# Will this change to a Trainium2 kernel pass its check?

The kernel runs 3 model parts in a row (vith, minicpm2, bitnet) on the 8 cores of one Trainium2 chip. It is written with Tile and Bass and kept as a source tree under src/, which a build step joins into one file. The check builds it, runs it in the instruction-level simulator with the race detector on, and compares the outputs with a reference. The source before the change passes.

## The change

~~~diff
--- a/src/schedule.py
+++ b/src/schedule.py
@@ -15,7 +15,7 @@
     vectors.load(k)
     weave(k, "embed", embed.turn(k))
     for half in (V0, V1):
-        weave(k, f"v_first{half.name}", v_norms.first(k, half), (warm(k, 4, 2, 2), 0, 1))
+        weave(k, f"v_first{half.name}", v_norms.first(k, half), (warm(k, 4, 2, 3), 0, 1))
         v_norms.share(k, half)
     m_tables.load(k, k.nc.sync)
     b_tables.load(k, k.nc.sync)
@@ -33,9 +33,9 @@
     ready = {}
     attn = v_attention.cut(k, ready)
     q1, oproj0 = v_qkv.run(k, V1, "q", ready, every=5, late=True), v_oproj.run(k, V0, (*banks.PRODUCTS, banks.SUM), lambda: attn.count(("taken", 3)))
-    weave(k, "v_attn", attn.steps(), (q1, 0, 1), (stream.beside(7), 0, 1), (warm(k, banks.SUM, 4, 1), 4, 1), (by(5, oproj0), 7, 1))
+    weave(k, "v_attn", attn.steps(), (q1, 0, 1), (stream.beside(7), 0, 1), (warm(k, banks.SUM, 3, 1), 4, 1), (by(5, oproj0), 7, 1), (warm(k, 5, 3, 1), 7, 1))
     v_oproj.share(k, V0)
-    weave(k, "v_oproj1", v_oproj.run(k, V1, banks=banks.HIGH))
+    weave(k, "v_oproj1", v_oproj.run(k, V1, banks=banks.HIGH), (warm(k, banks.SUM, 5, 1), 0, 2))
     v_oproj.share(k, V1)
     keys = [(lo, min(60, lo + 8), (0, 1, 3, 4)[i % 4], i % 2 == 0) for i, lo in enumerate(range(0, 60, 8))]
     weave(k, "v_keys", b_cache.turns(k, keys[:6]))
~~~

## Review

The change alters warm arguments in src/schedule.py and adds two warm threads, one with bank 5 and one beside v_oproj1. Where is warm defined, and which lines of src/ name it or weave?

~~~text
$ grep -rnE '\bwarm\b|def weave|def by\b|\bbanks\.[A-Z]+|^[A-Z_]+ *=.*[0-9]' src
src/minicpm2/config.py:1:NAME = "minicpm2"
src/minicpm2/config.py:2:WIDTH = 1536
src/minicpm2/config.py:3:TILES = WIDTH // 128
src/minicpm2/config.py:4:TILE_OF = [*range(10), 0, 1]
src/minicpm2/config.py:5:HEADS = 3
src/minicpm2/config.py:6:DIM = 64
src/minicpm2/config.py:7:HIDDEN = 480
src/minicpm2/config.py:8:HID_STARTS = (0, 128, 256, 352)
src/minicpm2/config.py:9:HID_TILES = 4
src/minicpm2/config.py:10:SCALE = 0.125
src/minicpm2/config.py:11:DAMP = 0.194
src/minicpm2/config.py:12:TILE_SIZES = (96, 80, 80, 128, 128)
src/minicpm2/config.py:13:TILE_STARTS = (0, 96, 176, 256, 384)
src/minicpm2/config.py:14:PART_TILES = {"a": (0,), "b": (1, 2), "c": (3, 4)}
src/minicpm2/output.py:13:    yield from residual.add(k, k.sb[f"m_x{n}"][:, t, :], rs, banks.SUM, scale=DAMP, copy16=k.sb[f"m_y{n}"][:, t, :], keep=False)
src/minicpm2/plan.py:9:PARTS = (HEADS + 2) * DIM
src/minicpm2/plan.py:59:SPLITS = {"m_wgate": 4, "m_wup": 4, "m_wdown": 4, **{f"m_hid{p.name}": 2 for p in THIRDS}}
src/minicpm2/attention.py:4:OPERANDS = [("m_q01", "m_kq", slice(0, 64)), ("m_q01", "m_k2", slice(0, 128)), ("m_kq", "m_k2", slice(0, 128))]
src/minicpm2/qkv.py:4:OUT = ("m_q01", "m_kq")
src/minicpm2/qkv.py:5:AT = {"a": 0, "b": 96, "c": 0}
src/minicpm2/qkv.py:6:NARROW = (0, 1, 0, 1, 0, 1, 0)
src/minicpm2/qkv.py:7:WIDE = (3, 4, 5, 6, 7, 3, 4)
src/minicpm2/norms.py:20:def second(k, part, bank=banks.SUM):
src/schedule.py:3:from src.common.matmul import by, warm
src/schedule.py:18:        weave(k, f"v_first{half.name}", v_norms.first(k, half), (warm(k, 4, 2, 2), 0, 1))
src/schedule.py:23:    weave(k, "warm_start", warm(k, 4, 1, 5))
src/schedule.py:27:    weave(k, "warm_first", warm(k, 4, 1, 8))
src/schedule.py:31:    weave(k, "v_kv1", v_qkv.run(k, V1, "vk"), (stream.beside(4), 0, 1), (m_tables.turn(k, banks.TURNS), 0, 1), (b_tables.build(k), 1, 1))
src/schedule.py:35:    q1, oproj0 = v_qkv.run(k, V1, "q", ready, every=5, late=True), v_oproj.run(k, V0, (*banks.PRODUCTS, banks.SUM), lambda: attn.count(("taken", 3)))
src/schedule.py:36:    weave(k, "v_attn", attn.steps(), (q1, 0, 1), (stream.beside(7), 0, 1), (warm(k, banks.SUM, 4, 1), 4, 1), (by(5, oproj0), 7, 1))
src/schedule.py:38:    weave(k, "v_oproj1", v_oproj.run(k, V1, banks=banks.HIGH))
src/schedule.py:42:    weave(k, "v_norm0", v_norms.second(k, V0), (warm(k, 5, 3, 2), 0, 1))
src/schedule.py:44:    weave(k, "v_norm1", v_norms.second(k, V1), (b_cache.turns(k, keys[6:]), 1, 1), (warm(k, 5, 3, 2), 0, 1), (m_mlp.clear(k), 3, 1), (m_attention.clear(k), 3, 1))
src/schedule.py:46:    weave(k, "v_warm", warm(k, 5, 1, 7))
src/schedule.py:51:    weave(k, "v_up1", v_mlp.up(k, V1, banks=banks.HIGH[:2]), (stream.beside(3), 2, 1))
src/schedule.py:66:    weave(k, "m_qkva", warm(k, 2, 1, 8), (m_qkv.cut(k, A, m_qkv.WIDE).steps(), 0, 1), (qkv_b.steps(1), 0, 1), (m_norms.keep_input(k, A), 0, 1))
src/schedule.py:67:    weave(k, "m_attna", attn.steps(6), (qkv_b.steps(), 0, 1), (stream.beside(6, 2), 0, 1), (warm(k, 2, 6, 1), 0, 1))
src/schedule.py:70:    weave(k, "m_firstc", _v1_to_m(k), (attn.steps(2), 0, 2), (m_norms.keep_input(k, B), 3, 1), (warm(k, 0, 4, 1), 0, 1))
src/schedule.py:72:    weave(k, "m_norm2a", m_norms.second(k, A), (attn.steps(2), 0, 1), (m_norms.keep_input(k, C), 2, 1), (warm(k, 0, 4, 1), 0, 1))
src/schedule.py:74:    weave(k, "m_attnb", attn.steps(), (v_output.turn(k, V0, (2, 2)), 0, 1), (warm(k, 0, 3, 2), 0, 1))
(125 lines in all)
~~~

The grep showed that src/schedule.py line 3 imports warm and by from src/common/matmul.py, and that warm is used in many weave lines. How does warm write its bank, and what does each argument mean?

~~~text
$ cat -n src/common/matmul.py | sed -n '1,80p'
1	from src.common.section import wait
2	def pipeline(k, groups, banks, take, every=None, late=False, ahead={}, across=False):
3	    pe, free, filled, issued = k.nc.tensor, {}, [], 0
4	    def evacuate():
5	        while filled:
6	            g, ps, count = filled.pop(0)
7	            free[banks[g % len(banks)]] = take(g, ps, count)
8	    for g, (rows, cols, products) in enumerate(groups):
9	        if g in ahead:
10	            ahead[g]()
11	        bank = banks[g % len(banks)]
12	        if bank in free:
13	            wait(pe, *free[bank])
14	        ps = k.bank(bank, rows, cols * len(products))
15	        order = [(i, s) for i, steps in enumerate(products) for s in range(len(steps))]
16	        if across:
17	            order.sort(key=lambda x: (x[1], x[0]))
18	        for at, (i, s) in enumerate(order):
19	            lhsT, rhs = products[i][s]
20	            start, stop = (at == 0, at == len(order) - 1) if across else (s == 0, s == len(products[i]) - 1)
21	            mm = pe.matmul(ps[:, i * cols : (i + 1) * cols], lhsT=lhsT, rhs=rhs, start=start, stop=stop)
22	            issued += 1
23	            if every and issued % every == 0 and at < len(order) - 1:
24	                yield
25	        filled.append((g, ps, k.pe.mark(mm)))
26	        if not late:
27	            evacuate()
28	        yield
29	        evacuate()
30	def by(steps, stage):
31	    for i, _ in enumerate(stage):
32	        if i % steps == steps - 1:
33	            yield
34	def warm(k, bank, steps, count):
35	    for step in range(steps):
36	        for _ in range(count):
37	            mm = k.nc.tensor.matmul(k.bank(bank, 128, 512), lhsT=k.sb["ident"][:], rhs=k.sb["filler"][:], start=True, stop=True)
38	        k.pe.mark(mm)
39	        if step == steps - 1:
40	            k.finish(pe=[bank, "ident", "filler"])
41	        yield
~~~

Where are the bank names, the weave function and the psum allocation defined in src/, and which lines use them?

~~~text
$ grep -rnE 'HIGH|PRODUCTS|banks\.SUM|^SUM|TURNS|def (weave|thread|psum|ps|bank|tile)|psum|tile_thread|thread_' src/common
src/common/norm.py:62:def scale(k, tag, out, tiles_of, squared, bias=None, bank=banks.SUM):
src/common/section.py:33:def weave(k, name, main, *others):
src/common/arena.py:68:        self.banks = [nc.alloc_psum_tensor(f"bank{i}", [128, 512], F32) for i in range(8)]
src/common/banks.py:1:PRODUCTS = (0, 1)
src/common/banks.py:3:HIGH = (3, 4, 5, 6)
src/common/banks.py:4:SUM = 2
src/common/banks.py:7:TURNS = (6, 7)
src/common/attention.py:37:        ps = k.bank16(banks.TURNS[u % 2], 128, len(unit.starts) * unit.rows)
src/common/attention.py:40:        cut.mark(("turn", u), "pe", tr, banks.TURNS[u % 2], p[u % RING], "ident")
src/common/attention.py:42:        unit, bank = units[u], banks.TURNS[u % 2]
src/common/attention.py:50:        cut.mark(("mixed", u), "pe", mixes[u].products(banks.TURNS[u % 2]), banks.TURNS[u % 2], *mixes[u].reads)
src/common/attention.py:56:            cut.mark(("taken", u), "act", mixes[u].take(banks.TURNS[u % 2]), banks.TURNS[u % 2], mixes[u].out)
src/common/kernel.py:9:    def bank(self, i, rows, cols, row0=0, col0=0):
src/common/kernel.py:11:    def bank16(self, i, rows, cols, row0=0, col0=0):
~~~

The lines of src/common/matmul.py show that warm writes all 128 by 512 of its bank on nc.tensor with no wait of its own, then calls finish with bank, ident and filler. Banks are SUM 2, HIGH 3 to 6, PRODUCTS 0 and 1, TURNS 6 and 7. How does weave order its stages?

~~~text
$ cat -n src/common/section.py | sed -n '1,80p'
1	from contextlib import contextmanager
2	SETS = 3
3	class Line:
4	    def __init__(self, tc, name):
5	        self.sem, self.count = tc.alloc_semaphore(name), 0
6	    def mark(self, inst):
7	        inst.then_inc(self.sem, 1)
8	        self.count += 1
9	        return self.count
10	def wait(engine, line, count):
11	    if count:
12	        engine.wait_ge(line.sem, count)
13	class Lines:
14	    def __init__(self, tc):
15	        self.sets = [{n: Line(tc, f"{n}{i}") for n in ("pe", "act", "dve", "pool")} for i in range(SETS)]
16	        self.turn = 0
17	    def next(self):
18	        self.turn += 1
19	        lines = self.sets[self.turn % SETS]
20	        for line in lines.values():
21	            line.count = 0
22	        return lines
23	@contextmanager
24	def section(k, name):
25	    lines = k.lines.next()
26	    k.pe, k.act, k.dve, k.pool = (lines[n] for n in ("pe", "act", "dve", "pool"))
27	    k.done = {}
28	    with k.tc.tile_critical(name=name, done=k.done):
29	        yield
30	        for line in lines.values():
31	            if line.count:
32	                k.done.setdefault((line.sem, line.count), [])
33	def weave(k, name, main, *others):
34	    with section(k, name):
35	        for i, _ in enumerate(main):
36	            for stage, first, every in others:
37	                if i >= first and (i - first) % every == 0:
38	                    next(stage, None)
39	        for stage, _, _ in others:
40	            for _ in stage:
41	                pass
~~~

weave puts its stages in one tile_critical section with manual semaphores, advances each side stage by index, and drains the leftovers after the main stage. What do k.finish and k.bank do, and where are counts attached to memory?

~~~text
$ cat -n src/common/kernel.py | sed -n '1,70p'
1	from src.common.hw import BF16
2	from src.common.section import Lines
3	class Kernel:
4	    def __init__(self, tc, ins, outs, arena):
5	        self.tc, self.nc, self.ins, self.outs = tc, tc.nc, ins, outs
6	        self.sb, self.banks = arena, arena.banks
7	        self.lines = Lines(tc)
8	        self.dram = {}
9	    def bank(self, i, rows, cols, row0=0, col0=0):
10	        return self.banks[i][row0 : row0 + rows, col0 : col0 + cols]
11	    def bank16(self, i, rows, cols, row0=0, col0=0):
12	        view = self.banks[i][row0 : row0 + rows, :].bitcast(BF16)
13	        return view[:, col0 : col0 + cols]
14	    def finish(self, **used):
15	        for name, things in used.items():
16	            line = getattr(self, name)
17	            assert line.count, name
18	            self.used(line, line.count, *things)
19	    def used(self, line, count, *things):
20	        self.done.setdefault((line.sem, count), []).extend(x[:] for t in things for x in self.sb.tensors(t))
21	    def named(self, *aps):
22	        return [self.sb.name_of[ap.tensor.name] for ap in aps]
~~~

In the attention section, which banks do the score stages use, and when are exponentials, turns and mixed products read?

~~~text
$ cat -n src/common/attention.py | sed -n '1,80p'
1	from src.common import banks
2	from src.common.hw import ALU, FN, X
3	RING = 3
4	class Unit:
5	    def __init__(self, rows, keys, score, starts, store, reads, out):
6	        self.rows, self.keys, self.score, self.starts, self.store, self.reads, self.out = rows, keys, score, starts, store, reads, out
7	class Mix:
8	    def __init__(self, products, take, reads, out):
9	        self.products, self.take, self.reads, self.out = products, take, reads, out
10	def run(cut, units, p, stat, mixes, by_act):
11	    k = cut.k
12	    pe, dve, act, sb = k.nc.tensor, k.nc.vector, k.nc.scalar, k.sb
13	    n, pending = len(units), []
14	    def views(u):
15	        unit = units[u]
16	        return unit, sb[p[u % RING]][0 : unit.rows, :], sb[stat[u % RING]][0 : unit.rows, :]
17	    def score(u):
18	        bank = banks.SCORES[u % 3]
19	        cut.wait(pe, ("exp", u - 3))
20	        cut.mark(("score", u), "pe", units[u].score(k.bank(bank, units[u].rows, units[u].keys)), bank, *units[u].reads)
21	    def peak(u):
22	        unit, w, st = views(u)
23	        bank = banks.SCORES[u % 3]
24	        ps = k.bank(bank, unit.rows, unit.keys)
25	        cut.wait(dve, ("score", u))
26	        cut.mark(("peak", u), "dve", dve.reduce_max(st[:, 0:1], ps, axis=X, negate=True), bank, stat[u % RING])
27	        cut.wait(act, ("peak", u), ("turn", u - RING))
28	        exp = act.activation(w[:, 0 : unit.keys], ps, FN.Exp, bias=st[:, 0:1], accum_out=st[:, 1:2])
29	        cut.mark(("exp", u), "act", exp, bank, p[u % RING], stat[u % RING])
30	    def turn(u):
31	        unit, w, st = views(u)
32	        cut.wait(dve, ("exp", u))
33	        cut.mark(("sum", u), "dve", dve.reciprocal(st[:, 2:3], st[:, 1:2]), stat[u % RING])
34	        cut.wait(dve, ("sum", u))
35	        cut.mark(("norm", u), "dve", dve.tensor_scalar(w[:, 0 : unit.keys], w[:, 0 : unit.keys], st[:, 2:3], None, op0=ALU.mult), stat[u % RING], p[u % RING])
36	        cut.wait(pe, ("free", u % 2), ("norm", u))
37	        ps = k.bank16(banks.TURNS[u % 2], 128, len(unit.starts) * unit.rows)
38	        for c, at in enumerate(unit.starts):
39	            tr = pe.transpose(ps[:, c * unit.rows : (c + 1) * unit.rows], w[:, at : at + 128], sb["ident"][0 : unit.rows, 0 : unit.rows])
40	        cut.mark(("turn", u), "pe", tr, banks.TURNS[u % 2], p[u % RING], "ident")
41	    def store(u):
42	        unit, bank = units[u], banks.TURNS[u % 2]
43	        src = k.bank16(bank, 128, len(unit.starts) * unit.rows).rearrange("p (c n) -> p c n", n=unit.rows)
44	        name, engine, copy = ("act", act, act.copy) if by_act(u) else ("dve", dve, dve.tensor_copy)
45	        cut.wait(engine, ("turn", u))
46	        cut.mark(("stored", u), name, copy(unit.store, src), bank, unit.out)
47	        cut.marks["free", u % 2] = cut.marks["stored", u]
48	    def mix(u):
49	        cut.wait(pe, ("stored", u - 1), ("stored", u))
50	        cut.mark(("mixed", u), "pe", mixes[u].products(banks.TURNS[u % 2]), banks.TURNS[u % 2], *mixes[u].reads)
51	        pending.append(u)
52	    def take_mixes():
53	        while pending:
54	            u = pending.pop(0)
55	            cut.wait(act, ("mixed", u))
56	            cut.mark(("taken", u), "act", mixes[u].take(banks.TURNS[u % 2]), banks.TURNS[u % 2], mixes[u].out)
57	            cut.marks["free", u % 2] = cut.marks["taken", u]
58	    def have(u):
59	        return 0 <= u < n and units[u] is not None
60	    cut.flush = take_mixes
61	    if have(0):
62	        score(0)
63	    for step in range(n + 2):
64	        if have(step + 1):
65	            score(step + 1)
66	        if have(step):
67	            peak(step)
68	        take_mixes()
69	        yield
70	        if have(step - 1):
71	            turn(step - 1)
72	        if have(step - 2):
73	            store(step - 2)
74	            if step - 2 in mixes:
75	                mix(step - 2)
~~~

finish lists the tensors in k.done under a semaphore and its current count, and attention.run scores unit u into banks.SCORES[u % 3], with take_mixes before each yield. Which banks is SCORES?

~~~text
$ grep -rnE . src/common/banks.py
1:PRODUCTS = (0, 1)
2:WIDE = (0, 1, 3, 4)
3:HIGH = (3, 4, 5, 6)
4:SUM = 2
5:LN_STAT = 7
6:SCORES = (3, 4, 5)
7:TURNS = (6, 7)
8:B_QKV, B_OPROJ = 0, 7
9:B_ROPE = (0, 1)
10:B_KEYS, B_ROWS, B_BACK = (2, 3), (4, 5), (6, 7)
11:B_MIX = (7, 5)
12:B_GATE, B_UP, B_HID = 4, 5, 6
13:B_DOWN = 7
~~~

Where do the vision files define the attention cut, its units, and the q and oproj runs?

~~~text
$ grep -rnE '^(def|from|[A-Z])|Unit\(|Mix\(|banks|pipeline|wait\(|units|k\.finish|k\.used|attention\.|yield' src/siglip
grep: src/siglip: No such file or directory
~~~

SCORES is banks 3, 4 and 5, so the added warm(k, 5, 3, 1) writes a score bank, and the path src/siglip does not exist. In which files of src/ are the vision cut, its units and the q and oproj runs?

~~~text
$ grep -rnE 'Unit\(|attention\.run|as v_|import.* v_|class Cut|def (cut|ident|turn_|tensors)|Mix\(|flush|\("filler|"filler"|pipeline\(' src
src/minicpm2/attention.py:32:    return attention.Mix(products, take, ["m_v", f"m_pt{n}"], out)
src/minicpm2/attention.py:33:def cut(k, parts, gap=0):
src/minicpm2/attention.py:41:                units.append(attention.Unit(rows, at + rows, _score(k, j, at, rows), TILE_STARTS[0 : i + 1], store, [*OPERANDS[j][0:2], "ident", "causal"], out))
src/minicpm2/attention.py:44:    return Cut(k, lambda c: attention.run(c, units, p, stat, mixes, by_act=lambda u: u % 2 == 0))
src/minicpm2/qkv.py:63:def cut(k, part, banks=NARROW):
src/schedule.py:7:from src.vith import attention as v_attention, embed, mlp as v_mlp, norms as v_norms, oproj as v_oproj, output as v_output, qkv as v_qkv
src/common/partial.py:14:    yield from pipeline(k, groups, banks, take, every, late, across=True)
src/common/arena.py:71:    def tensors(self, thing):
src/common/cut.py:3:class Cut:
src/common/cut.py:5:        self.k, self.marks, self.uses, self.flush = k, {}, {}, lambda: None
src/common/cut.py:20:        self.flush()
src/common/consts.py:10:    ("filler", (128, 512), BF16, "start", "end"),
src/common/consts.py:20:    g.memset(sb["filler"][:], 0.0)
src/common/attention.py:60:    cut.flush = take_mixes
src/common/matmul.py:2:def pipeline(k, groups, banks, take, every=None, late=False, ahead={}, across=False):
src/common/matmul.py:37:            mm = k.nc.tensor.matmul(k.bank(bank, 128, 512), lhsT=k.sb["ident"][:], rhs=k.sb["filler"][:], start=True, stop=True)
src/common/matmul.py:40:            k.finish(pe=[bank, "ident", "filler"])
src/vith/mlp.py:21:    yield from pipeline(k, groups, banks, take)
src/vith/attention.py:22:    return attention.Mix(products, take, ["v_v", f"v_pt{n}"], f"v_mix{n}")
src/vith/attention.py:23:def cut(k, ready):
src/vith/attention.py:30:                units.append(attention.Unit(128, TOKENS, _score(k, part, j, part.first + i * 128, ready), range(0, TOKENS, 128), store, ["v_q", "v_k"], out))
src/vith/attention.py:33:    return Cut(k, lambda c: attention.run(c, units, p, stat, mixes, by_act=lambda u: u % 2 == 0))
src/vith/qkv.py:30:    def turn_values():
src/vith/qkv.py:42:    yield from pipeline(k, groups, PRODUCTS, take, every, late, ahead)
src/bitnet/scores.py:39:    def turn_back(self):
~~~

Vision units are made in src/vith/attention.py line 30, with TOKENS keys each, and the cut comes from src/common/cut.py. How many units are in the list, what engine work does _score issue, and in which units are the Mix entries?

~~~text
$ cat -n src/vith/attention.py | sed -n '1,40p'
1	from src.common import attention
2	from src.common.cut import Cut
3	from src.common.hw import TOKENS
4	from src.common.parts import HALVES, V1
5	from src.common.section import wait
6	from src.vith.config import DIM, HEADS
7	def _score(k, part, j, at, ready):
8	    def go(ps):
9	        if part is V1:
10	            wait(k.nc.tensor, k.dve, ready["q", j])
11	        return k.nc.tensor.matmul(ps, lhsT=k.sb["v_q"][:, j, at : at + 128], rhs=k.sb["v_k"][:, j, :], start=True, stop=True)
12	    return go
13	def _mix(k, part, j):
14	    sb, pe, n = k.sb, k.nc.tensor, part.name
15	    def products(bank):
16	        ps = k.bank(bank, DIM, part.count)
17	        for c in range(4):
18	            mm = pe.matmul(ps, lhsT=sb["v_v"][:, c, j * DIM : (j + 1) * DIM], rhs=sb[f"v_pt{n}"][:, j, c, :], start=c == 0, stop=c == 3)
19	        return mm
20	    def take(bank):
21	        return k.nc.scalar.copy(sb[f"v_mix{n}"][0:DIM, j, :], k.bank(bank, DIM, part.count))
22	    return attention.Mix(products, take, ["v_v", f"v_pt{n}"], f"v_mix{n}")
23	def cut(k, ready):
24	    units, mixes = [], {}
25	    for part in HALVES:
26	        for j in range(HEADS):
27	            for i in range(2):
28	                out = f"v_pt{part.name}"
29	                store = k.sb[out][:, j, :, i * 128 : (i + 1) * 128]
30	                units.append(attention.Unit(128, TOKENS, _score(k, part, j, part.first + i * 128, ready), range(0, TOKENS, 128), store, ["v_q", "v_k"], out))
31	            mixes[len(units) - 1] = _mix(k, part, j)
32	    p, stat = [f"v_p{i}" for i in range(attention.RING)], [f"v_stat{i}" for i in range(attention.RING)]
33	    return Cut(k, lambda c: attention.run(c, units, p, stat, mixes, by_act=lambda u: u % 2 == 0))
~~~

The lines did not print HEADS; units hold 2 per head per half, with a Mix on the second, and bank 5 takes units 2, 5 and on. In the output product, which engines empty its banks and which finish line names bank 2?

~~~text
$ cat -n src/vith/oproj.py | sed -n '1,60p'
1	from src.common import exchange, partial
2	from src.common.banks import PRODUCTS
3	from src.common.section import wait
4	from src.vith.config import HEADS, TILES
5	def run(k, part, banks=PRODUCTS, mixed=lambda: 0, late=False):
6	    sb, n = k.sb, part.name
7	    wait(k.nc.tensor, k.act, mixed())
8	    yield from partial.project(
9	        k, part, sb[f"v_part{n}"][:], range(TILES),
10	        lambda s, m: sb["v_wo"][:, s, m * 128 : (m + 1) * 128], lambda s: sb[f"v_mix{n}"][:, s, :],
11	        HEADS, banks, ["v_wo", f"v_mix{n}"], late=late,
12	    )
13	def share(k, part):
14	    exchange.swap(k, k.sb[f"v_rs{part.name}"][:], k.sb[f"v_part{part.name}"][:])
~~~

The vision output product delegates to partial.project with the banks given, and waits on k.act for the mixed count. What do src/common/partial.py and src/common/cut.py finish and mark for those banks?

~~~text
$ grep -rnE '^HEADS =|^TOKENS =|def (project|take|steps|count|mark|finish|turn_done|__init__)\(|self\.(uses|marks|flush|body|go)|k\.finish\(.*\bbanks\b|\*banks|in enumerate\(banks|yield from pipeline|return \[.*(banks|tensor)|k\.(act|dve), k\.|yield$|for _ in' src/common
src/common/parts.py:3:    def __init__(self, name, slot, width, first):
src/common/norm.py:40:    k.finish(pe=[banks.LN_STAT, "ones", *k.named(x16)], dve=[banks.LN_STAT, f"nm_xg_{tag}", *k.named(x, gain)], act=[f"nm_sq_{tag}", f"nm_xg_{tag}"])
src/common/norm.py:41:    yield
src/common/norm.py:60:    yield
src/common/norm.py:72:    wait(nc.vector, k.dve, k.dve.count)
src/common/norm.py:80:    yield
src/common/partial.py:3:def project(k, part, out, tiles, lhs, rhs, steps, banks, reads, every=None, late=False):
src/common/partial.py:9:    def take(g, ps, v):
src/common/partial.py:14:    yield from pipeline(k, groups, banks, take, every, late, across=True)
src/common/partial.py:15:    k.finish(pe=[*banks, *reads], dve=[*banks, *k.named(out)], act=[*banks, *k.named(out)])
src/common/section.py:4:    def __init__(self, tc, name):
src/common/section.py:6:    def mark(self, inst):
src/common/section.py:14:    def __init__(self, tc):
src/common/section.py:26:    k.pe, k.act, k.dve, k.pool = (lines[n] for n in ("pe", "act", "dve", "pool"))
src/common/section.py:29:        yield
src/common/section.py:40:            for _ in stage:
src/common/arena.py:41:    def __init__(self, pieces):
src/common/arena.py:51:    def __init__(self, nc, entries, splits, stages):
src/common/arena.py:73:            return [self.banks[thing]]
src/common/cut.py:4:    def __init__(self, k, body):
src/common/cut.py:5:        self.k, self.marks, self.uses, self.flush = k, {}, {}, lambda: None
src/common/cut.py:6:        self.body, self.over = body(self), False
src/common/cut.py:7:    def mark(self, key, engine, inst, *used):
src/common/cut.py:9:        self.marks[key] = line, line.mark(inst)
src/common/cut.py:11:            self.uses[engine, thing] = line.count
src/common/cut.py:15:            if key in self.marks:
src/common/cut.py:16:                wait(engine, *self.marks[key])
src/common/cut.py:17:    def count(self, key):
src/common/cut.py:18:        return self.marks[key][1]
src/common/cut.py:20:        self.flush()
src/common/cut.py:21:        for (engine, thing), count in self.uses.items():
src/common/cut.py:23:        self.marks, self.uses = {}, {}
src/common/cut.py:24:    def steps(self, n=None):
src/common/cut.py:26:            if next(self.body, _END) is _END:
src/common/cut.py:30:            yield
src/common/stream.py:5:    def __init__(self, name, src, stage, view=lambda t: t[:], cut=1, piece=0):
src/common/stream.py:21:    def __init__(self, k, loads, stages):
src/common/stream.py:41:        for _ in range(count):
src/common/stream.py:48:            yield
src/common/stream.py:51:            for _ in range(min(each, count)):
(58 lines in all)
~~~

src/common/partial.py line 15 finishes the banks for pe, dve and act, and HIGH holds banks 3 to 6. The vision HEADS, the body of project and Cut.mark in full were not shown. Does the changed kernel pass the check?

## Verdict

1. The change lengthens idle matmuls on bank 4, takes one step from those on bank 2, and adds idle matmuls on bank 5 in v_attn from index 7 and on bank 2 in v_oproj1. warm itself adds no wait (src/common/matmul.py 34-41).
2. Bank 5 is SCORES[2], for each unit u with u % 3 == 2. The vision HEADS was not printed; the wait on ("taken", 3) for the V0 product fits 2 heads, so likely 8 units, the last on bank 5 being unit 5. Its readers are peak(5) and exp(5). Step 6 issues turn(5) after its yield, and turn(5) waits on norm(5), which follows sum(5) and exp(5), which follows peak(5). The added matmuls come after the yield of step 7, behind turn(5) on nc.tensor. Closed if HEADS is 2; with 3 heads unit 8 would race.
3. Bank 2 in v_attn: the old steps fell at indices 4 to 7, the new at 4 to 6, on the same engine as the output product.
4. Bank 2 in v_oproj1: the product there uses banks 3 to 6. The earlier product reports bank 2 for pe, dve and act (partial.py 15), so entry to the critical section likely waits on its readers; the library's side was not read.
5. Counts: mark returns the current count of k.pe, so added marks shift later waits with them. warm finishes at its own last mark. warm itself adds no wait.
6. The weightiest risk, bank 5, comes out ordered.

Forecast: passes.

## The check

~~~text
tile_stack_vith_minicpm2_bitnet.py: 51 modules, 1853 lines
Relative error of output 0 in the simulator: 3.357e-03
Relative error of output 1 in the simulator: 3.805e-03
Relative error of output 2 in the simulator: 6.495e-03
1 passed
~~~

## What the pass rests on

The changed kernel passed, with relative errors of 3.357e-03, 3.805e-03 and 6.495e-03; the output does not show what ordered bank 5. This patch moves the start index of the bank 5 warm stage from 7 to 5 and leaves the rest. Does the check then report an access to bank 5 that nothing orders?

Start index 7 places the idle matmuls on bank 5 behind turn(5) on nc.tensor, whose wait on norm(5) covers exp(5) and peak(5), the readers of the scores of unit 5 in that bank. With start index 5 the first idle matmul comes after the yield of step 5, before turn(5). The score matmul issued ahead of it, score(6), waits for exp(3) and, if unit 6 is of V1, for its query (src/vith/attention.py 9-10), not for peak(5) or exp(5). The matmul can then write bank 5 while nc.vector or nc.scalar still has to read it, so the race detector should report the write against those reads.

~~~diff
--- a/src/schedule.py
+++ b/src/schedule.py
@@ -33,7 +33,7 @@
     ready = {}
     attn = v_attention.cut(k, ready)
     q1, oproj0 = v_qkv.run(k, V1, "q", ready, every=5, late=True), v_oproj.run(k, V0, (*banks.PRODUCTS, banks.SUM), lambda: attn.count(("taken", 3)))
-    weave(k, "v_attn", attn.steps(), (q1, 0, 1), (stream.beside(7), 0, 1), (warm(k, banks.SUM, 3, 1), 4, 1), (by(5, oproj0), 7, 1), (warm(k, 5, 3, 1), 7, 1))
+    weave(k, "v_attn", attn.steps(), (q1, 0, 1), (stream.beside(7), 0, 1), (warm(k, banks.SUM, 3, 1), 4, 1), (by(5, oproj0), 7, 1), (warm(k, 5, 3, 1), 5, 1))
     v_oproj.share(k, V0)
     weave(k, "v_oproj1", v_oproj.run(k, V1, banks=banks.HIGH), (warm(k, banks.SUM, 5, 1), 0, 2))
     v_oproj.share(k, V1)
~~~

The check should fail with PsumBankConflict on bank 5, in the v_attn section: the idle matmul on nc.tensor against the read of the scores of unit 5 by nc.vector or nc.scalar.

~~~text
tile_stack_vith_minicpm2_bitnet.py: 51 modules, 1853 lines
E   concourse.bass_interp.WorkerRaceCondition: Worker process crashed during simulation: 1 (exit code 1), 2 (exit code 1), 3 (exit code 1), 4 (exit code 1), 5 (exit code 1), 6 (exit code 1), 7 (exit code 1), 8 (exit code 1)
E   Worker 1 raised bass_rust.PsumBankConflict: PSUM bank conflict (core 0): PE WRITE(bank5) and the earlier DVE READ(bank5) both use PSUM bank 5, partitions 0-31, and nothing orders them: the earlier instruction is DVE instruction #50 and engine PE is only synchronized with DVE instructions through #49. Two engines may not access one 2048-byte PSUM bank within the same 32-partition quadrant at the same time, reads included and whether or not their bytes overlap (here partitions 0-127 on DVE and 0-127 on PE): the bank is one single-ported RAM per partition and the hardware does not arbitrate. On trn2 the NEFF runs to completion and NRT reports TRAINIUM_NC_ERROR_TYPE_PSUM_COLLISION (NRT_EXEC_COMPLETED_WITH_ERR, code 1004), a colliding read can return corrupted data and a colliding Activation or DVE write is mostly dropped; measured for every pairing of a PE write, an Activation read or write and a DVE read or write in one block, clean across quadrants and across banks. Order the two with a semaphore wait, or put them on different banks. (neuron-cc's scheduler fences such pairs, in a p
E   Prior Instruction I-929 : DVE TensorReduce wait:S[pe0]>=18 out=[dt.float32@timed_kernel/v_stat2_149_set:[[4, 128], [1, 1]]] in=[dt.float32@bank5_set:[[512, 128], [1, 512]]] op=AluOpType.max axis=AxisListType.X negate=True  update:S[dve0]++1 layer=timed_kernel
E   Current Instruction I-936 :  PE Matmult out=[dt.float32@bank5_set:[[512, 128], [1, 512]]] in=[dt.bfloat16@timed_kernel/filler_99_set:[[512, 128], [1, 512]], dt.bfloat16@timed_kernel/ident_94_set:[[128, 128], [1, 128]]] start_tensor_calc=True stop_tensor_calc=True tile_size=(128, 128) tile_position=(0, 0)  update:S[pe0]++1 layer=timed_kernel
E   Prior READ AP: PhysicalAccessPattern(ap=[[512, 128], [1, 512]], offset=0, dtype=dt.float32, dynamic_ap_info=None, memref='bank5', memsetref='bank5_set', shape_register=None, bass_ap=None)
E   Current WRITE AP: PhysicalAccessPattern(ap=[[512, 128], [1, 512]], offset=0, dtype=dt.float32, dynamic_ap_info=None, memref='bank5', memsetref='bank5_set', shape_register=None, bass_ap=None)
E   Prior Instruction Traceback:
E     File "test_sim_stack_vith_minicpm2_bitnet.py", line 1161, in test_tile_stack_vith_minicpm2_bitnet
E       _rtest()
E     File "test_sim_stack_vith_minicpm2_bitnet.py", line 867, in test_tile_stack_vith_minicpm2_bitnet
E       _ret = tile_stack_vith_minicpm2_bitnet_kernel(tc, ins, outs)
E     File "src/main.py:20, in tile_stack_vith_minicpm2_bitnet_kernel
E       schedule__run(k, common_stream__Stream(k, vith_plan__LOADS + bitnet_plan__KEYS + minicpm2_plan__LOADS + bitnet_plan__LOADS, schedule__STAGES))
E     File "src/schedule.py:145, in schedule__run
E       schedule___vith(k, stream)
E     File "src/schedule.py:36, in schedule___vith
E       common_section__weave(k, "v_attn", attn.steps(), (q1, 0, 1), (stream.beside(7), 0, 1), (common_matmul__warm(k, common_banks__SUM, 3, 1), 4, 1), (common_matmul__by(5, oproj0), 7, 1), (common_matmul__warm(k, 5, 3, 1), 5, 1))
E     File "src/common/section.py:35, in common_section__weave
E       for i, _ in enumerate(main):
E     File "src/common/cut.py:26, in steps
E       if next(self.body, common_cut___END) is common_cut___END:
E     File "src/common/attention.py:67, in common_attention__run
E       peak(step)
E     File "src/common/attention.py:26, in peak
E       cut.mark(("peak", u), "dve", dve.reduce_max(st[:, 0:1], ps, axis=common_hw__X, negate=True), bank, stat[u % common_attention__RING])
E   Current Instruction Traceback:
E     File "test_sim_stack_vith_minicpm2_bitnet.py", line 1161, in test_tile_stack_vith_minicpm2_bitnet
E       _rtest()
E     File "test_sim_stack_vith_minicpm2_bitnet.py", line 867, in test_tile_stack_vith_minicpm2_bitnet
E       _ret = tile_stack_vith_minicpm2_bitnet_kernel(tc, ins, outs)
E     File "src/main.py:20, in tile_stack_vith_minicpm2_bitnet_kernel
E       schedule__run(k, common_stream__Stream(k, vith_plan__LOADS + bitnet_plan__KEYS + minicpm2_plan__LOADS + bitnet_plan__LOADS, schedule__STAGES))
E     File "src/schedule.py:145, in schedule__run
E       schedule___vith(k, stream)
E     File "src/schedule.py:36, in schedule___vith
E       common_section__weave(k, "v_attn", attn.steps(), (q1, 0, 1), (stream.beside(7), 0, 1), (common_matmul__warm(k, common_banks__SUM, 3, 1), 4, 1), (common_matmul__by(5, oproj0), 7, 1), (common_matmul__warm(k, 5, 3, 1), 5, 1))
E     File "src/common/section.py:38, in common_section__weave
E       next(stage, None)
E     File "src/common/matmul.py:37, in common_matmul__warm
E       mm = k.nc.tensor.matmul(k.bank(bank, 128, 512), lhsT=k.sb["ident"][:], rhs=k.sb["filler"][:], start=True, stop=True)
E   (The other workers' errors are in this exception's `raised`, and on stderr.)
1 failed
~~~

## Why

In v_attn, bank 5 is SCORES[2] (src/common/banks.py), and warm writes it without a wait of its own (src/common/matmul.py). With start index 7 the idle matmuls follow turn(5) on nc.tensor, which waits for norm(5), behind sum(5), exp(5) and peak(5) (src/common/attention.py); that check passed. With start index 5 they begin before turn(5), and the check raised PsumBankConflict: the idle matmul's write against peak's reduce_max, DVE instruction #50, with PE synchronized only through #49. The runs do not isolate the wait of turn(5), and none varies bank 2 alone. To carry away: in v_attn, overwriting the scores of a unit in bank 5 held behind an nc.tensor wait covering that unit's peak and exp, and failed with an idle matmul issued ahead of such a wait.

Read before the verdict: src/common/matmul.py:1-80, src/common/section.py:1-80, src/common/kernel.py:1-70, src/common/attention.py:1-80, src/vith/attention.py:1-40, src/vith/oproj.py:1-60.
